# Will this change to a Trainium2 kernel pass its check?

The kernel runs 3 model parts in a row (bertl, olmo1, exaone) on the 8 cores of one Trainium2 chip. It is written with Tile and Bass and kept as a source tree under src/, which a build step joins into one file. The check builds it, runs it in the instruction-level simulator with the race detector on, and compares the outputs with a reference. The source before the change passes.

## The change

~~~diff
--- a/src/bertl/close.py
+++ b/src/bertl/close.py
@@ -1,21 +1,24 @@
 from src.bertl.config import EPS, VECTORS, group, pieces
 from src.common import rows, shares, vectors
-from src.common.order import after, end
-def run(k, name):
-    nc, t, g = k.nc, k.t, group(name)
-    ve, pe = k.ve[3], k.pe[3]
-    bank, sbank = (k.bank[i] for i in ((0, 1) if name == "A" else (3, 4)))
-    z, y0, tmp = (t[f"b_{n}{name}"] for n in ("z", "y0", "st"))
-    got = [t[f"b_g{p}"] for p in pieces(name)]
+from src.common.order import end
+BANKS = {"A": (0, 1), "B": (3, 4)}
+def add(k, name):
+    nc, t, g, pe = k.nc, k.t, group(name), k.pe[3]
+    bank, got = k.bank[BANKS[name][0]], [t[f"b_g{p}"] for p in pieces(name)]
     with k.section(f"b_close{name}") as ends:
         nc.tensor.matmul(bank[:, 0 : g.width], t["ident"][:], t[f"b_x1{name}"][:], start=True, stop=False, skip_group_check=True)
         vectors.add(k, bank, t[f"b_vec{name}"][:, VECTORS.index("b_down"), :], g.parts, g.width)
         pe.up(shares.add(k, bank, g.tok, range(g.parts), g.width, got, begun=True)[1])
-        after(nc.vector, pe)
+        end(ends, pe, bank, *got, t["ident"], t["sel16"], t[f"b_x1{name}"], t[f"b_vec{name}"], t[f"sel{g.parts}"])
+def norm(k, name):
+    t, g, ve = k.t, group(name), k.ve[3]
+    bank, sbank = (k.bank[i] for i in BANKS[name])
+    z, y0, tmp = (t[f"b_{n}{name}"] for n in ("z", "y0", "st"))
+    with k.section(f"b_norm_m{name}") as ends:
         rowz = bank[:, 0 : g.width]
         mean, rstd = rows.stats(k, rowz, g, tmp[:], sbank, EPS)
         rows.apply(k, y0[:], rowz, mean, rstd, t[f"b_g_m{name}"][:], t[f"b_b_m{name}"][:], z[:])
         end(ends, ve, z, y0, tmp, bank, sbank, t[f"b_g_m{name}"], t[f"b_b_m{name}"], t["eps5"])
-        end(ends, pe, *got, t["ident"], t["sel16"], t[g.mean], t[f"b_x1{name}"], t[f"b_vec{name}"], t[f"sel{g.parts}"])
+        end(ends, k.pe[3], t[g.mean])
         end(ends, k.po[2], t["half"])
 
--- a/src/bertl/ffn.py
+++ b/src/bertl/ffn.py
@@ -1,29 +1,31 @@
-from src.bertl.config import group, pieces
+from src.bertl.config import group
 from src.common import shares
 from src.common.base import ACT, P
 from src.common.order import end
-def up(k, name):
+def up(k, name, half):
     nc, t, g = k.nc, k.t, group(name)
     made, done = k.pe[0], k.ac[0]
-    hid, xg, n, blocks = t[f"b_hid{name}"], t[f"b_xg{name}"], 8 * g.tok, g.width // P
-    tiles = [(q * blocks + b, b * P + q * g.tok) for b in range(blocks) for q in range(g.parts)]
-    with k.section(f"b_up{name}") as ends:
+    hid, xg, blocks = t[f"b_hid{name}"], t[f"b_xg{name}{half}"], g.width // P
+    tiles = [(q * blocks + b, (b * g.parts + q) * 32) for b in range(blocks) for q in range(g.parts)]
+    with k.section(f"b_up{name}{half}") as ends:
         for j in range(4):
+            bank = k.bank[j][:, 0:256]
             for i, (kt, at) in enumerate(tiles):
-                ins = nc.tensor.matmul(k.bank[j][:, 0:n], t["b_wup"][:, kt, j::4], xg[:, :, at : at + g.tok], start=i == 0, stop=i == len(tiles) - 1)
+                ins = nc.tensor.matmul(bank, t["b_wup"][:, kt, j::4], xg[:, :, at : at + 32], start=i == 0, stop=i == len(tiles) - 1)
                 if not i and not j:
                     k.pe[1].up(ins)
             made.up(ins)
             nc.scalar.wait_ge(made.sem, j + 1)
-            done.up(nc.scalar.activation(shares.by_piece(hid[:, j, :], g.tok // 16), shares.by_core(k.bank[j][:, 0:n], g.tok // 16), ACT.Gelu_apprx_tanh, bias=t["b_bup"][:, j : j + 1], scale=1.0))
+            done.up(nc.scalar.activation(shares.by_piece(hid[:, j, 256 * half : 256 * half + 256], 2), shares.by_core(bank, 2), ACT.Gelu_apprx_tanh, bias=t["b_bup"][:, j : j + 1], scale=1.0))
         end(ends, done, hid, t["b_bup"], *k.bank[0:4])
         end(ends, made, xg, t["b_wup"])
 def down(k, name, lo, hi):
-    t, g, jobs = k.t, group(name), []
+    t, jobs = k.t, []
     hid = t[f"b_hid{name}"]
-    for h, p in list(enumerate(pieces(name)))[lo:hi]:
+    for n in range(lo, hi):
+        h, c = n // 2, n % 2 * 512
         xs = [hid[:, j, h * P : h * P + P] for j in range(4)]
-        jobs += [(t[f"b_s{p}"], slice(c, c + 512), xs, [t["b_wdn"][:, j, c : c + 512] for j in range(4)]) for c in (0, 512)]
+        jobs.append((t[f"b_s{name}{h}"], slice(c, c + 512), xs, [t["b_wdn"][:, j, c : c + 512] for j in range(4)]))
     banks = [k.bank[i] for i in ((4, 5, 6, 7) if name == "A" else (3, 4, 7))]
     shares.make(k, f"b_down{name}{lo}", jobs, (t["b_wdn"], hid), banks, by_act=name == "B")
 
--- a/src/bertl/out.py
+++ b/src/bertl/out.py
@@ -40,9 +40,10 @@
         end(ends, k.po[2], t["half"])
 def flip(k, name, g):
     t, ve = k.t, k.ve[3]
-    flips, out = [k.bank[i] for i in BANKS[name][2:]], t[f"b_x1t{name}"]
+    flips, outs = [k.bank[i] for i in BANKS[name][2:]], [t[f"b_x1t{name}{h}"] for h in range(g.tok // 32)]
     with k.section(f"b_flip{name}") as ends:
-        rows.flip(k, out, t[f"b_x1{name}"][:], flips, g.width)
-        end(ends, ve, out, *flips)
+        for out, at in zip(outs, rows.flip(k, outs, t[f"b_x1{name}"][:], flips, g.width)):
+            end(ends, ve, out, at=at)
+        end(ends, ve, *flips)
         end(ends, k.pe[3], t[f"b_x1{name}"], t["ident"])
 
--- a/src/bertl/plan.py
+++ b/src/bertl/plan.py
@@ -29,9 +29,8 @@
             (f"b_st{n}", 98 * KB + (0 if a else 64), (P, 12), F32, "b_out", "o_out"),
             (f"b_y0{n}", 204 * KB + (0 if a else 1024), (P, g.width), BF, "b_close", "o_out"),
         ]
-    for n, at, to in (("A", 94 * KB + 512, 51), ("B", 95 * KB + 512, 59)):
-        width = 512 if n == "A" else 256
-        rows += [(f"b_x1t{n}", at, (P, width), BF, "b_out", "b_up"), (f"b_xg{n}", to * KB, (P, 8, width), BF, "b_out", "b_down")]
+    for i, n in enumerate(("A0", "A1", "B0")):
+        rows += [(f"b_x1t{n}", 94 * KB + 512 * (i + 1), (P, 256), BF, "b_out", "b_up"), (f"b_xg{n}", (51 + 4 * i) * KB, (P, 8, 256), BF, "b_out", "b_down")]
     for i, n in enumerate((*pieces("A"), *pieces("B"))):
         rows += [(f"b_{x}{n}", (at + 2 * i) * KB, (P, 1024), BF, "b_attend", last) for x, at, last in (("s", 69, "o_enter"), ("g", 81, "o_out" if n in pieces("B") else "b_close"))]
     return rows
--- a/src/common/rows.py
+++ b/src/common/rows.py
@@ -38,7 +38,7 @@
         ve.up(nc.vector.tensor_scalar(out, scratch, rstd, None, ALU.mult))
     else:
         ve.up(nc.vector.scalar_tensor_tensor(out, scratch, rstd, bias, ALU.mult, ALU.add))
-def flip(k, out, src, banks, width, step=1):
+def flip(k, outs, src, banks, width, step=1):
     nc, t, ve, pe = k.nc, k.t, k.ve[3], k.pe[3]
     n = width // len(banks)
     after(nc.tensor, ve)
@@ -49,7 +49,14 @@
             block = src[:, b::step] if step > 1 else src[:, b * 128 : b * 128 + 128]
             ins = nc.tensor.transpose(to[:, j * 128 : j * 128 + 128], block, t["ident"][:])
         pe.up(ins)
-    for i, bank in enumerate(banks):
-        nc.vector.wait_ge(pe.sem, pe.n - len(banks) + 1 + i)
-        ve.up(nc.vector.tensor_copy(out[:, i * n : i * n + n], bank[:].bitcast(src.dtype)[:, 0:n]))
+    made = []
+    for j, out in enumerate(outs):
+        for i, bank in enumerate(banks):
+            if not j:
+                nc.vector.wait_ge(pe.sem, pe.n - len(banks) + 1 + i)
+            have = bank[:].bitcast(src.dtype)[:, 0:n].rearrange("p (x h i) -> p h x i", h=len(outs), i=32)[:, j]
+            m = n // len(outs)
+            ve.up(nc.vector.tensor_copy(out[:, i * m : i * m + m].rearrange("p (x i) -> p x i", i=32), have))
+        made.append(ve.n)
+    return made
 
--- a/src/olmo1/attend.py
+++ b/src/olmo1/attend.py
@@ -79,7 +79,7 @@
         soft.expo(1)
         nc.scalar.wait_ge(mixed.sem, 2)
         kept.up(nc.scalar.copy(t["o_r"][:], ro))
-        end(ends, made, t["o_ng"], *(t[f"o_raw{n}"] for n in "qkv"), t["swap"], bank[3])
+        end(ends, made, t["o_ng0"], t["o_ng1"], *(t[f"o_raw{n}"] for n in "qkv"), t["swap"], bank[3])
         end(ends, mixed, t["o_qk0"], t["o_qk1"], t["o_v"], t["o_p"], t["o_pT"], t["o_inv"], t["ident"], t["causal"])
         end(ends, soft.exped, *bank[0:2], t["o_sm"])
         end(ends, soft.copied, bank[4])
@@ -94,7 +94,7 @@
         for v in range(2):
             ins = qkv.values(k, 1, v, k.bank[7])
         made.up(ins)
-        end(ends, made, t["o_ng"], *(t[f"o_raw{n}"] for n in "qkv"), k.bank[5], k.bank[7])
+        end(ends, made, t["o_ng1"], *(t[f"o_raw{n}"] for n in "qkv"), k.bank[5], k.bank[7])
 def second(k):
     nc, t, bank = k.nc, k.t, k.bank
     made, raw, turned = k.pe[3], k.ac[3], k.ve[4]
--- a/src/olmo1/enter.py
+++ b/src/olmo1/enter.py
@@ -15,8 +15,10 @@
 def flip(k):
     t, ve = k.t, k.ve[3]
     with k.section("o_enter_flip") as ends:
-        rows.flip(k, t["o_nt"], t["o_n0"][:], [k.bank[5], k.bank[6]], 512, step=4)
-        end(ends, ve, t["o_nt"], k.bank[5], k.bank[6])
+        outs = [t["o_nt0"], t["o_nt1"]]
+        for out, at in zip(outs, rows.flip(k, outs, t["o_n0"][:], [k.bank[5], k.bank[6]], 512, step=4)):
+            end(ends, ve, out, at=at)
+        end(ends, ve, k.bank[5], k.bank[6])
         end(ends, k.pe[3], t["ident"], t["o_n0"])
 def residual(k):
     nc, t = k.nc, k.t
--- a/src/olmo1/out.py
+++ b/src/olmo1/out.py
@@ -1,7 +1,7 @@
 from src.common import rows, shares, vectors
 from src.common.order import after, end
 from src.olmo1.config import EPS, G
-BANKS = {"A": (0, 1, 2, 5), "B": (6, 4, 7, 5)}
+BANKS = {"A": (0, 1, 2, 4), "B": (6, 4, 7, 5)}
 def project(k, name):
     t, jobs, mix = k.t, [], k.t[f"o_mixT{'AB'.index(name)}"]
     for h in range(2):
@@ -36,7 +36,7 @@
     t, ve = k.t, k.ve[3]
     flips, out = [k.bank[i] for i in BANKS[name][2:]], t[f"o_ht{name}"]
     with k.section(f"o_flip{name}") as ends:
-        rows.flip(k, out, t[f"o_h2{name}"][:], flips, 512, step=4)
+        rows.flip(k, [out], t[f"o_h2{name}"][:], flips, 512, step=4)
         end(ends, ve, out, *flips)
         end(ends, k.pe[3], t[f"o_h2{name}"], t["ident"])
 
--- a/src/olmo1/plan.py
+++ b/src/olmo1/plan.py
@@ -6,8 +6,8 @@
     rows += [(f"o_cs{i}", (9 + i) * KB, (P, 4, P), BF, "start", "o_enter") for i in range(2)]
     rows += [("vec_a", 11 * KB, (P, 4, 4), BF, "start", "b_flip"), ("cols", 205 * KB + 512, (P, 16), F32, "b_flip", "b_down")]
     rows += [("o_cst", 194 * KB, (P, 2, 512), BF, "o_enter", "o_qkv")]
-    rows += [("o_n0", 96 * KB, (P, 512), BF, "b_close", "o_enter"), ("o_nt", 97 * KB, (P, 512), BF, "b_close", "o_enter")]
-    rows += [("o_ng", 175 * KB, (P, 8, 512), BF, "o_enter", "o_qkv")]
+    rows += [("o_n0", 96 * KB, (P, 512), BF, "b_close", "o_enter"), *((f"o_nt{i}", 97 * KB + 512 * i, (P, 256), BF, "b_close", "o_enter") for i in range(2))]
+    rows += [(f"o_ng{i}", (175 + 4 * i) * KB, (P, 8, 256), BF, "o_enter", "o_qkv") for i in range(2)]
     rows += [("o_rope", 77 * KB, (P, 4, 2, 256), BF, "o_qkv", "o_attend")]
     rows += [(f"o_qk{h}", (188 + 2 * h) * KB, (P, 2, 512), BF, "o_qkv", "o_attend") for h in range(2)]
     rows += [("o_v", 192 * KB, (P, 4, 256), BF, "o_qkv", "o_attend")]
--- a/src/olmo1/qkv.py
+++ b/src/olmo1/qkv.py
@@ -1,16 +1,16 @@
 from src.common.base import ACT, ALU, P
 from src.olmo1.config import SCALE
-TILES = [(4 * q + b, b * 128 + q * 64) for b in range(4) for q in range(2)]
+TILES = [(4 * q + b, b * 64 + q * 32) for b in range(4) for q in range(2)]
 def project(k, g, h, bank):
     for i, n in enumerate("qk"):
         for j, (kt, at) in enumerate(TILES):
-            w, x = k.t[f"o_raw{n}"][:, kt, 128 * h : 128 * h + 128], k.t["o_ng"][:, :, at + 32 * g : at + 32 * g + 32]
+            w, x = k.t[f"o_raw{n}"][:, kt, 128 * h : 128 * h + 128], k.t[f"o_ng{g}"][:, :, at : at + 32]
             ins = k.nc.tensor.matmul(bank[:, 256 * i : 256 * i + 256], w, x, start=not i and not j, stop=j == 7, skip_group_check=True)
     return ins
 def values(k, g, v, bank):
     for j, (kt, at) in enumerate(TILES):
         for r in range(4):
-            x = k.t["o_ng"][:, 4 * v + r, at + 32 * g : at + 32 * g + 32]
+            x = k.t[f"o_ng{g}"][:, 4 * v + r, at : at + 32]
             to = bank[32 * r : 32 * r + 32, v * 256 : v * 256 + 256]
             ins = k.nc.tensor.matmul(to, x, k.t["o_rawv"][:, kt, :], start=not v and not j, stop=j == 7, skip_group_check=True)
     return ins
--- a/src/schedule.py
+++ b/src/schedule.py
@@ -35,7 +35,7 @@
     bridge(k, 7, 14)
     b_flip.run(k)
     out, got = ({n: [t[f"b_{x}{p}"] for p in pieces(n)] for n in "AB"} for x in "sg")
-    with meeting(k, [*got["A"], *got["B"], t["b_xgA"], t["b_xgB"]], sems=4) as m:
+    with meeting(k, [*got["A"], *got["B"], *(t[f"b_xg{c}"] for c in ("A0", "A1", "B0"))], sems=5) as m:
         b_attend.run(k)
         b_out.project(k, "A")
         scatter(m, 0, got["A"], out["A"])
@@ -44,93 +44,100 @@
         o_tables.columns(k)
         b_out.spread(k, ("g_a", "b_a"))
         b_out.residual(k)
-        e_loads.past(k, "k", 0, 2, gate=(k.pe[0], 1))
         bridge(k, 5, 8)
         b_out.add(k, "A")
         b_out.norm(k, "A", A)
         b_out.add(k, "B")
         b_out.flip(k, "A", A)
-        gather(m, 2, t["b_xgA"][:], t["b_x1tA"][:])
+        for i in range(2):
+            gather(m, 2 + i, t[f"b_xgA{i}"][:], t[f"b_x1tA{i}"][:])
         b_out.norm(k, "B", B)
         b_out.flip(k, "B", B)
-        gather(m, 3, t["b_xgB"][:], t["b_x1tB"][:])
+        gather(m, 4, t["b_xgB0"][:], t["b_x1tB0"][:])
     b_out.spread(k, ("g_m", "b_m"))
     o_fold.run(k, "q")
     bridge(k, 3, 6)
     o_loads.projections(k, "kv", gate=(k.pe[1], 1))
-    e_loads.past(k, "k", 2, 3)
-    with meeting(k, [*got["A"], *got["B"], t["o_ng"]], sems=4) as m:
-        b_ffn.up(k, "A")
-        for i in (0, 2):
-            b_ffn.down(k, "A", i, i + 2)
-            scatter(m, i // 2, got["A"][i : i + 2], out["A"][i : i + 2])
-        b_ffn.up(k, "B")
-        o_fold.run(k, "k")
+    e_loads.past(k, "k", 0, 3)
+    with meeting(k, [*got["A"], t["o_ng0"], t["o_ng1"]], sems=4) as m:
+        b_ffn.up(k, "A", 0)
+        b_ffn.up(k, "A", 1)
+        for i in range(2):
+            b_ffn.down(k, "A", 4 * i, 4 * i + 4)
+            scatter(m, i, got["A"][2 * i : 2 * i + 2], out["A"][2 * i : 2 * i + 2])
+        b_ffn.up(k, "B", 0)
         o_loads.output(k, gate=(k.pe[3], 1))
-        e_loads.past(k, "k", 3, 4)
-        b_close.run(k, "A")
+        o_loads.hidden(k, "g", (0,))
+        b_close.add(k, "A")
         b_ffn.down(k, "B", 0, 1)
+        b_close.norm(k, "A")
+        b_ffn.down(k, "B", 1, 3)
         o_enter.norm(k)
-        b_ffn.down(k, "B", 1, 2)
+        b_ffn.down(k, "B", 3, 4)
         o_enter.flip(k)
-        gather(m, 3, t["o_ng"][:], t["o_nt"][:])
-        scatter(m, 2, got["B"], out["B"])
+        for i in range(2):
+            gather(m, 2 + i, t[f"o_ng{i}"][:], t[f"o_nt{i}"][:])
+    o_fold.run(k, "k")
     o_fold.run(k, "v")
     o_tables.run(k)
     o_enter.residual(k)
-    bridge(k, 7, 24)
+    bridge(k, 7, 16)
 def olmo1(k):
     t = k.t
     o_loads.gain(k)
-    o_loads.hidden(k, "g", range(6), gate=(k.pe[3], 1))
+    o_loads.hidden(k, "g", range(1, 8), gate=(k.pe[3], 1))
     out, got = ({n: [t[f"o_{x}{n}{h}"] for h in range(2)] for n in "AB"} for x in "sg")
     late = {i: o_attend.Late(k, i) for i in (2, 3)}
-    with meeting(k, [*got["A"], *got["B"], t["o_hgA"]], sems=3) as m:
+    share, late_share = ([t[f"b_{x}{p}"] for p in pieces("B")] for x in "sg")
+    with meeting(k, [*got["A"], *got["B"], t["o_hgA"], *late_share], sems=4) as m:
+        scatter(m, 3, late_share, share)
         o_attend.first(k)
         o_out.project(k, "A")
         scatter(m, 0, got["A"], out["A"])
         o_attend.rest(k)
-        e_keys.run(k, 0, 2)
-        o_attend.second(k)
-        e_keys.run(k, 2, 4)
-        late[2].score()
         o_out.spread(k)
-        o_loads.hidden(k, "g", (6, 7), gate=(k.pe[1], 1))
+        e_keys.run(k, 0, 4)
+        e_loads.past(k, "k", 3, 4, gate=(k.pe[1], 1))
         o_out.add(k, "A")
         o_out.norm(k, "A")
         o_out.flip(k, "A")
         gather(m, 2, t["o_hgA"][:], t["o_htA"][:])
-        late[2].turn()
-        b_close.run(k, "B")
-        e_keys.run(k, 4, 6)
-        late[2].mix()
-        e_keys.run(k, 6, 8)
-        late[3].score()
+        b_close.add(k, "B")
+        b_close.norm(k, "B")
+        o_attend.second(k)
+        e_keys.run(k, 4, 8, by_act=True)
         o_loads.hidden(k, "u", range(8), gate=(k.pe[0], 1))
         o_loads.down(k, 2, 8)
         o_ffn.gates(k, 0, 1)
+        late[2].score()
+        o_ffn.gates(k, 1, 3)
+        late[2].turn()
+        late[3].score()
+        o_ffn.gates(k, 3, 4)
+        late[2].mix()
         late[3].turn()
-        o_ffn.gates(k, 1, 2)
+        o_ffn.gates(k, 4, 5)
         late[3].mix()
-        o_ffn.gates(k, 2, 3)
+        o_ffn.gates(k, 5, 6)
         o_out.project(k, "B")
         scatter(m, 1, got["B"], out["B"])
     y0 = {n: k.nc.dram_tensor(f"y0{n}", [8, 128, g.width], BF) for n, g in GROUPS}
-    o_ffn.gates(k, 3, 7)
+    o_ffn.gates(k, 6, 8)
     e_attend.clear(k)
+    o_ffn.ups(k, 0, 3)
     o_out.add(k, "B")
     o_loads.down(k, 0, 2)
     e_loads.queries(k)
     e_loads.past(k, "v", 0, 4)
     with meeting(k, [t["o_hgB"], *y0.values()]) as m:
-        o_ffn.gates(k, 7, 8)
+        o_ffn.ups(k, 3, 4)
         o_out.norm(k, "B")
-        o_ffn.ups(k, 0, 2)
+        o_ffn.ups(k, 4, 6)
         o_out.flip(k, "B")
         gather(m, 0, t["o_hgB"][:], t["o_htB"][:])
         for i, n in enumerate("AB"):
             gather(m, 1 + i, y0[n][:, :, :], t[f"b_y0{n}"][:])
-        o_ffn.ups(k, 2, 8)
+        o_ffn.ups(k, 6, 8)
     store_y0(k, y0)
 def shares_of(k, name):
     return ([[k.t[f"o_d{x}{name}{h}{i}"] for h in range(2)] for i in range(3)] for x in "sg")
@@ -182,30 +189,31 @@
     e_out.add_norm(k, "a", True)
     o_ffn.gate_up(k, "B", 13, 14)
     e_out.flip(k)
-    o_ffn.gate_up(k, "B", 14, 15)
+    o_ffn.gate_up(k, "B", 14, 16)
     e_ffn.run(k)
-    o_ffn.gate_up(k, "B", 15, 16)
     send, recv = shares_of(k, "B")
     with meeting(k, [*sum(recv, []), t["e_parts1"], t["o_allA"], *(t[f"o_allB{i}"] for i in range(3))], sems=8) as m:
+        o_ffn.down(k, "B", 0)
+        scatter(m, 0, recv[0], send[0])
+        send_rows(k, m, 4)
+        store_rows(k, "A")
+        o_ffn.down(k, "B", 1)
+        scatter(m, 1, recv[1], send[1])
         e_out.partial(k, "m", [f"e_wd{i}" for i in range(4)], "e_hid")
         gather_rows(m, 3, t["e_parts1"][:], t["e_part"][:])
-        send_rows(k, m, 4)
-        store_rows(k, "A")
-        o_ffn.down(k, "B", 0)
-        scatter(m, 0, recv[0], send[0])
-        e_out.total(k, "m", "e_parts1")
-        o_ffn.down(k, "B", 1)
-        scatter(m, 1, recv[1], send[1])
-        e_out.add_norm(k, "m", False)
         o_close.run(k, "B", (0,))
+        send_rows(k, m, 5, 0)
+        store_rows(k, "B", 0)
         o_ffn.down(k, "B", 2)
         scatter(m, 2, recv[2], send[2])
+        o_close.run(k, "B", (1,))
+        send_rows(k, m, 6, 1)
+        store_rows(k, "B", 1)
+        e_out.total(k, "m", "e_parts1")
+        e_out.add_norm(k, "m", False)
+        o_close.run(k, "B", (2,))
+        send_rows(k, m, 7, 2)
         for q in range(4):
             k.stores.put(k.outs[2][:, q * 512 : q * 512 + 512], t["e_xb"][32 * q : 32 * q + 16, :])
-        send_rows(k, m, 5, 0)
-        store_rows(k, "B", 0)
-        for i in (1, 2):
-            o_close.run(k, "B", (i,))
-            send_rows(k, m, 5 + i, i)
-            store_rows(k, "B", i)
+        store_rows(k, "B", 2)
 
~~~

## Review

The diff re-splits gathered tiles and reorders sections in src/schedule.py, src/bertl and src/olmo1. It moves the bertl B scatter into the olmo1 meeting as index 3. Where does src/olmo1/plan.py place o_n0, o_nt, o_ng and the tiles that are live while the moved bertl B shares are still waiting?

~~~text
$ cat -n src/olmo1/plan.py | sed -n '1,43p'
1	from src.common.arena import KB
2	from src.common.base import BF, F32, P
3	def table():
4	    rows = [(f"o_raw{n}", at * KB, (P, 16, 256), BF, first, "o_qkv") for n, at, first in (("q", 155, "start"), ("k", 139, "b_up"), ("v", 147, "b_up"))]
5	    rows += [("o_fold", 163 * KB, (P, 4, 256), F32, "b_out", "b_down")]
6	    rows += [(f"o_cs{i}", (9 + i) * KB, (P, 4, P), BF, "start", "o_enter") for i in range(2)]
7	    rows += [("vec_a", 11 * KB, (P, 4, 4), BF, "start", "b_flip"), ("cols", 205 * KB + 512, (P, 16), F32, "b_flip", "b_down")]
8	    rows += [("o_cst", 194 * KB, (P, 2, 512), BF, "o_enter", "o_qkv")]
9	    rows += [("o_n0", 96 * KB, (P, 512), BF, "b_close", "o_enter"), ("o_nt", 97 * KB, (P, 512), BF, "b_close", "o_enter")]
10	    rows += [("o_ng", 175 * KB, (P, 8, 512), BF, "o_enter", "o_qkv")]
11	    rows += [("o_rope", 77 * KB, (P, 4, 2, 256), BF, "o_qkv", "o_attend")]
12	    rows += [(f"o_qk{h}", (188 + 2 * h) * KB, (P, 2, 512), BF, "o_qkv", "o_attend") for h in range(2)]
13	    rows += [("o_v", 192 * KB, (P, 4, 256), BF, "o_qkv", "o_attend")]
14	    rows += [("o_p", 184 * KB, (P, 2, 2, 512), BF, "o_attend", "o_attend"), ("o_pT", 163 * KB, (P, 2, 2, 512), BF, "o_attend", "o_attend")]
15	    rows += [(f"o_mixT{i}", (198 + i) * KB, (P, 2, 256), BF, "o_attend", "o_out") for i in range(2)]
16	    rows += [("o_r", 201 * KB, (P, 2, 256), BF, "o_attend", "o_attend")]
17	    rows += [("o_sm", 205 * KB + 704, (P, 2, 4), F32, "o_attend", "o_attend"), ("o_inv", 205 * KB + 736, (P, 2, 2), BF, "o_attend", "o_attend")]
18	    rows += [("o_st0", 205 * KB + 768, (P, 12), F32, "b_close", "o_enter")]
19	    rows += [("o_wo", 131 * KB, (P, 2, 2048), BF, "b_out", "o_out")]
20	    for n, x, at in (("A", "s", (123, 127)), ("A", "g", (107, 111)), ("B", "s", (147, 151)), ("B", "g", (99, 103))):
21	        rows += [(f"o_{x}{n}{h}", at[h] * KB, (P, 2048), BF, "o_attend", "o_out") for h in range(2)]
22	    rows += [(f"o_wg{i}", (35 + 4 * i) * KB, (P, 2, 1024), BF, "o_qkv", "o_upB") for i in range(8)]
23	    rows += [(f"o_wu{i}", (67 + 4 * i) * KB, (P, 2, 1024), BF, "o_ffnA", "o_upB") for i in range(8)]
24	    rows += [(f"o_wd{j}", (99 + 4 * j) * KB, (P, 2048), BF, "o_ffnA", "o_downB") for j in range(8)]
25	    rows += [("o_gm", 183 * KB, (P, 512), BF, "o_attend", "o_out"), ("o_vec", 200 * KB, (4, 512), BF, "o_qkv", "o_out"), ("o_hid", 131 * KB, (P, 8, 256), BF, "o_ffnA", "o_downB")]
26	    rows += [("o_u", 196 * KB, (P, 512), F32, "o_out", "e_keys")]
27	    rows += [("o_sgA", 163 * KB, (P, 8, 256), BF, "o_ffnA", "o_ffnA")]
28	    rows += [("o_sg", 163 * KB, (P, 2, 256), BF, "o_closeA", "o_upB")]
29	    for i, n in enumerate("AB"):
30	        rows += [
31	            (f"o_yd{n}", (202 + i) * KB, (P, 512), BF, "o_enter", "o_out"),
32	            (f"o_x1{n}", (175 + 2 * i) * KB, (P, 512), F32, "o_out", "o_close" + n),
33	            (f"o_h2{n}", (179 + i) * KB, (P, 512), BF, "o_out", "o_ffnA"),
34	            (f"o_ht{n}", (181 + i) * KB, (P, 512), BF, "o_out", "o_ffnA"),
35	            (f"o_hg{n}", (184 if i else 167) * KB, (P, 8, 512), BF, "e_keys" if i else "o_out", "o_upB" if i else "o_ffnA"),
36	            (f"o_st{n}", 205 * KB + 832 + 64 * i, (P, 12), F32, "o_out", "o_out"),
37	        ]
38	    rows += [("o_y1A", 164 * KB, (P, 512), BF, "o_closeA", "end"), ("o_allA", 51 * KB, (P, 8, 512), BF, "o_downB", "end")]
39	    for i in range(3):
40	        rows += [(f"o_allB{i}", (59 + 8 * i) * KB, (P, 8, 512), BF, "o_downB", "end"), (f"o_y1B{i}", (83 + i) * KB, (P, 512), BF, "o_downB", "end")]
41	        for n, first, last in (("A", "o_ffnA", "o_closeA"), ("B", "o_downB", "o_closeB")):
42	            rows += [(f"o_d{x}{n}{h}{i}", (base + 4 * h + (0, 2, 3)[i]) * KB, (P, 512 if i else 1024), BF, first, last) for x, base in (("s", 135), ("g", 143)) for h in range(2)]
43	    return rows
~~~

The olmo1 plan showed o_rope at 77 KB from o_qkv on; the bertl plan's rows in the diff showed b_s from 69 KB to o_enter, so the B share may be sent later than its life. The diff also puts bank 4 for bank 5 in the A row of src/olmo1/out.py and moves o_out.spread. Which banks do the sections of out.py use?

~~~text
$ cat -n src/olmo1/out.py | sed -n '1,41p'
1	from src.common import rows, shares, vectors
2	from src.common.order import after, end
3	from src.olmo1.config import EPS, G
4	BANKS = {"A": (0, 1, 2, 5), "B": (6, 4, 7, 5)}
5	def project(k, name):
6	    t, jobs, mix = k.t, [], k.t[f"o_mixT{'AB'.index(name)}"]
7	    for h in range(2):
8	        xs = [mix[:, i, h * 128 : h * 128 + 128] for i in range(2)]
9	        jobs += [(t[f"o_s{name}{h}"], slice(c, c + 512), xs, [t["o_wo"][:, i, c : c + 512] for i in range(2)]) for c in range(0, 2048, 512)]
10	    banks = [k.bank[i] for i in ((0, 1, 2, 4) if name == "A" else (3, 4, 5, 7))]
11	    shares.make(k, f"o_project{name}", jobs, (mix, t["o_wo"]), banks)
12	def add(k, name):
13	    nc, t, made = k.nc, k.t, k.pe[1]
14	    bank, got = k.bank[BANKS[name][0]], [t[f"o_g{name}{h}"] for h in range(2)]
15	    with k.section(f"o_add{name}") as ends:
16	        nc.tensor.matmul(bank[:], t["ident"][:], t[f"o_yd{name}"][:], start=True, stop=False, skip_group_check=True)
17	        made.up(shares.add(k, bank, G.tok, range(4), G.width, got, begun=True)[1])
18	        end(ends, made, bank, t["ident"], t["sel16"], t[f"o_yd{name}"], *got)
19	def spread(k):
20	    vectors.spread(k, "o_spread", [(k.t["o_gm"], k.t["o_vec"], k.t["o_vec"][:], G.parts)], (7,))
21	def norm(k, name):
22	    nc, t = k.nc, k.t
23	    ve, kept = k.ve[3], k.ac[3]
24	    bank, sbank = (k.bank[i] for i in BANKS[name][:2])
25	    x1, h2, tmp = (t[f"o_{n}{name}"] for n in ("x1", "h2", "st"))
26	    with k.section(f"o_norm{name}") as ends:
27	        mean, rstd = rows.stats(k, bank[:], G, tmp[:], sbank, EPS)
28	        rows.apply(k, h2[:], bank[:], mean, rstd, t["o_gm"][:], None, t["o_u"][:])
29	        after(nc.scalar, ve)
30	        kept.up(nc.scalar.copy(x1[:], bank[:]))
31	        end(ends, ve, h2, tmp, sbank, t["o_u"], t["o_gm"], t["eps6"])
32	        end(ends, kept, x1, bank)
33	        end(ends, k.pe[3], t["mean4"])
34	        end(ends, k.po[2], t["half"])
35	def flip(k, name):
36	    t, ve = k.t, k.ve[3]
37	    flips, out = [k.bank[i] for i in BANKS[name][2:]], t[f"o_ht{name}"]
38	    with k.section(f"o_flip{name}") as ends:
39	        rows.flip(k, out, t[f"o_h2{name}"][:], flips, 512, step=4)
40	        end(ends, ve, out, *flips)
41	        end(ends, k.pe[3], t[f"o_h2{name}"], t["ident"])
~~~

out.py line 20 spreads into bank 7, and the new b_close B uses bank 3. Which tiles and banks do second and the Late steps use, now that gates and the load of o_wu stand before the first Late step?

~~~text
$ cat -n src/olmo1/attend.py | sed -n '98,159p'
98	def second(k):
99	    nc, t, bank = k.nc, k.t, k.bank
100	    made, raw, turned = k.pe[3], k.ac[3], k.ve[4]
101	    with k.section("o_second") as ends:
102	        for h in range(2):
103	            qkv.keep(k, bank[3 + 2 * h], h, raw)
104	            after(nc.tensor, raw)
105	            made.up(qkv.swap(k, bank[3 + 2 * h], h))
106	        raw.up(nc.scalar.copy(t["o_v"][:, 2:4, :], bank[7][:].rearrange("p (t c) -> p t c", t=2)))
107	        for h in range(2):
108	            nc.vector.wait_ge(raw.sem, 2 + 2 * h)
109	            if h:
110	                after(nc.vector, turned)
111	            qkv.turn(k, 1, h, bank[3 + 2 * h], h, turned, (made.sem, 1 + h))
112	        end(ends, made, t["swap"])
113	        end(ends, raw, t["o_v"], bank[7])
114	        end(ends, turned, t["o_rope"], t["o_cst"], t["o_qk0"], t["o_qk1"], bank[3], bank[5])
115	class Late:
116	    def __init__(self, k, i):
117	        self.k, self.i = k, i
118	        self.a, self.b, self.to = ((3, 5, 4), (3, 5, 7))[i - 2]
119	        scores = [k.bank[j][:, 0 : (i + 1) * P].unsqueeze(1) for j in (self.a, self.b)]
120	        self.soft = Softmax(k, lambda u: (i + 1) * P, lambda u: scores, [k.bank[self.to]], k.t["o_p"], k.t["o_sm"], k.t["o_inv"][:, i - 2 : i - 1, :])
121	        self.po, self.ro = (k.bank[j][:].rearrange("p (h c) -> p h c", h=2) for j in (6, 2))
122	    def score(self):
123	        k, t, soft = self.k, self.k.t, self.soft
124	        with k.section(f"o_score{self.i}") as ends:
125	            score(k, soft, 0, self.i)
126	            soft.best(0)
127	            soft.expo(0)
128	            soft.inverse(0)
129	            end(ends, soft.scored, t["o_qk0"], t["o_qk1"], t["ident"], t["causal"])
130	            end(ends, soft.exped, k.bank[self.a], k.bank[self.b], t["o_p"], t["o_sm"])
131	            end(ends, soft.recip, t["o_sm"], t["o_inv"])
132	    def turn(self):
133	        k, t, soft = self.k, self.k.t, self.soft
134	        with k.section(f"o_turn{self.i}") as ends:
135	            soft.turn(0, wait=False)
136	            copy(k, soft, 0, self.i)
137	            end(ends, soft.flipped, t["o_p"], t["ident"])
138	            end(ends, soft.copied, t["o_pT"], k.bank[self.to])
139	    def mix(self):
140	        k, t, nc = self.k, self.k.t, self.k.nc
141	        mixed, kept, scaled = k.pe[2], k.ac[1], k.ve[3]
142	        last = self.i == 3
143	        with k.section(f"o_mix{self.i}") as ends:
144	            if last:
145	                for h in range(2):
146	                    for u in range(2):
147	                        ins = nc.tensor.matmul(self.ro[:, h, u * P : (u + 1) * P], t["o_inv"][:, u, h : h + 1].to_broadcast([P, P]), t["ident"][:], start=True, stop=True, skip_group_check=True)
148	                mixed.up(ins)
149	                nc.scalar.wait_ge(mixed.sem, 1)
150	                kept.up(nc.scalar.copy(t["o_r"][:], self.ro))
151	                end(ends, kept, k.bank[2])
152	                end(ends, mixed, t["o_inv"], t["ident"])
153	            mix(k, None, 0, self.i, self.po, mixed)
154	            end(ends, mixed, t["o_v"], t["o_pT"], k.bank[6])
155	            if last:
156	                nc.vector.wait_ge(kept.sem, 1)
157	                nc.vector.wait_ge(mixed.sem, 2)
158	                scale(k, 1, self.po, scaled)
159	                end(ends, scaled, t["o_mixT1"], t["o_r"], k.bank[6])
~~~

attend.py lines 101 to 112 showed second reading banks 3, 5 and 7, while out.py line 20 spreads into bank 7 and the new b_close B uses bank 3. The olmo1 plan has both o_pT and o_sgA at 163 KB. Which part of o_pT do the Late steps write and read in the first lines of attend.py, against the columns of o_sgA that gates writes?

~~~text
$ cat -n src/olmo1/attend.py | sed -n '1,25p'
1	from src.common.base import ACT, ALU, P
2	from src.common.order import after, end
3	from src.common.shares import by_core, by_piece
4	from src.common.softmax import Softmax
5	from src.olmo1 import qkv
6	def score(k, soft, u, i):
7	    nc, t = k.nc, k.t
8	    lo, m = i * P, (i + 1) * P
9	    for h in range(2):
10	        to, qk = soft.head(u, h), t[f"o_qk{h}"]
11	        nc.tensor.matmul(to, qk[:, 0, lo:m], qk[:, 1, 0:m], start=True, stop=False)
12	        ins = nc.tensor.matmul(to[:, lo:m], t["ident"][:], t["causal"][:], start=False, stop=True)
13	    soft.scored.up(ins)
14	def mix(k, soft, u, i, po, count):
15	    if soft:
16	        k.nc.tensor.wait_ge(*soft.copied_at(u))
17	    for h in range(2):
18	        for j in range(i + 1):
19	            ins = k.nc.tensor.matmul(po[:, h, i % 2 * P : i % 2 * P + P], k.t["o_v"][:, j, h * P : (h + 1) * P], k.t["o_pT"][:, i % 2, h, j * P : (j + 1) * P], start=j == 0, stop=j == i, skip_group_check=True)
20	    count.up(ins)
21	def copy(k, soft, u, i):
22	    soft.copy(u, k.t["o_pT"][:, i % 2, :, 0 : (i + 1) * P].rearrange("p h (j c) -> p h j c", c=P))
23	def scale(k, g, po, count):
24	    for h in range(2):
25	        count.up(k.nc.vector.tensor_tensor(by_piece(k.t[f"o_mixT{g}"][:, h, :], 2), by_core(po[:, h, :], 2), by_core(k.t["o_r"][:, h, :], 2), ALU.mult))
~~~

The lines of attend.py name the columns of o_pT. The other side: which columns of o_sgA do gates and ups write and read in src/olmo1/ffn.py?

~~~text
$ cat -n src/olmo1/ffn.py | sed -n '1,36p'
1	from src.common import shares
2	from src.common.base import ACT, ALU, P
3	from src.common.order import after, end
4	from src.common.shares import by_core, by_piece
5	from src.olmo1.config import PARTS
6	TILES = [(4 * q + b, b * P + q * 32) for b in range(4) for q in range(4)]
7	def project(k, name, n, j, bank):
8	    for i, (kt, at) in enumerate(TILES):
9	        w = k.t[f"o_w{n}{kt // 2}"][:, kt % 2, j * P : (j + 1) * P]
10	        ins = k.nc.tensor.matmul(bank[:, 0:256], w, k.t[f"o_hg{name}"][:, :, at : at + 32], start=i == 0, stop=i == 15)
11	    return ins
12	def gates(k, lo, hi):
13	    nc, t = k.nc, k.t
14	    made, acted = k.pe[0], k.ac[0]
15	    with k.section(f"o_gates{lo}") as ends:
16	        for j in range(lo, hi):
17	            if j >= lo + 4:
18	                nc.tensor.wait_ge(acted.sem, j - lo - 3)
19	            made.up(project(k, "A", "g", j, k.bank[j % 4]))
20	            nc.scalar.wait_ge(made.sem, j - lo + 1)
21	            acted.up(nc.scalar.activation(t["o_sgA"][:, j, :], k.bank[j % 4][:, 0:256], ACT.Silu))
22	        end(ends, made, *(t[f"o_wg{i}"] for i in range(8)), t["o_hgA"])
23	        end(ends, acted, t["o_sgA"], *(k.bank[j % 4] for j in range(lo, min(hi, lo + 4))))
24	def ups(k, lo, hi):
25	    nc, t = k.nc, k.t
26	    made, done = k.pe[0], k.ve[0]
27	    with k.section(f"o_ups{lo}") as ends:
28	        for j in range(lo, hi):
29	            if j >= lo + 4:
30	                nc.tensor.wait_ge(done.sem, j - lo - 3)
31	            made.up(project(k, "A", "u", j, k.bank[j % 4]))
32	            nc.vector.wait_ge(made.sem, j - lo + 1)
33	            done.up(nc.vector.tensor_tensor(by_piece(t["o_hid"][:, j, :], 2), by_core(k.bank[j % 4][:, 0:256], 2), by_core(t["o_sgA"][:, j, :], 2), ALU.mult))
34	        end(ends, made, t["o_hgA"], *(t[f"o_wu{i}"] for i in range(8)))
35	        end(ends, done, t["o_sgA"], t["o_hid"], *(k.bank[j % 4] for j in range(lo, min(hi, lo + 4))))
36	def gate_up(k, name, lo, hi):
~~~

ffn.py shows the gate columns. Into which bank and columns does vectors.spread write, given the argument (7,) of o_out.spread?

~~~text
$ cat -n src/common/vectors.py | sed -n '1,17p'
1	from src.common.order import end
2	SEL = {2: "sel2", 4: "sel4"}
3	def add(k, bank, rows, parts, width):
4	    return k.nc.tensor.matmul(bank[:, 0:width], k.t[SEL[parts]][:], rows, start=False, stop=False, skip_group_check=True)
5	def spread(k, name, jobs, banks):
6	    nc, made, done = k.nc, k.pe[2], k.ac[2]
7	    with k.section(name) as ends:
8	        for i, (dst, src, rows, parts) in enumerate(jobs):
9	            bank, width = k.bank[banks[i % len(banks)]], dst.shape[1]
10	            if i >= len(banks):
11	                nc.tensor.wait_ge(done.sem, i - len(banks) + 1)
12	            made.up(nc.tensor.matmul(bank[:, 0:width], k.t[SEL[parts]][:], rows, start=True, stop=True))
13	            nc.scalar.wait_ge(made.sem, i + 1)
14	            done.up(nc.scalar.copy(dst[:], bank[:, 0:width]))
15	            end(ends, done, dst)
16	            end(ends, made, src, k.t[SEL[parts]])
17	        end(ends, done, *(k.bank[b] for b in banks[: len(jobs)]))
~~~

vectors.py line 12 showed the spread starting a matmul in bank 7; attend.py line 22 puts late[2] in o_pT half 0, and ffn.py line 21 puts gates 0 to 3 in the same first 2 KB at 163 KB. Where do the docs handle reads of overlapping tensors?

~~~text
$ grep -rnE '[Oo]verlap|stale|another tensor|uninit|unwritten|alloc_sbuf_tensor_at' docs
(library or docs, not printed)
~~~

The docs grep pointed to docs/trainium-docs/programming-models/02-tile.md lines 154 to 160 on aliases placed at shared bytes and on listed semaphores. What do those lines require of aliases such as o_sgA and o_pT?

~~~text
$ cat -n docs/trainium-docs/programming-models/02-tile.md | sed -n '140,185p'
(library or docs, not printed)
~~~

Line 154 of 02-tile.md, on sections with done=, says that in code outside such a section's body, and where a body begins and ends, Tile keeps tensors that alloc_sbuf_tensor_at put on common bytes under different names in order, as it would overlapping uses of a single tensor; so the late[2] turn between gates and ups likely builds. Does the simulator then reject a read of o_sgA bytes that o_pT has written, or does it compute on with them?

~~~text
$ grep -rnE '(overwritten|clobbered|written|owned|reused|killed|freed) by|no longer (hold|own|valid)|use.after.free|belongs? to (a|an)other|shadow|[Ii]nvalid read|other tensor|different tensor' lib/concourse
(library or docs, not printed)
~~~

The library grep pointed to bass_interp.py line 2868, which mentions a shadow-init step. What do the declarations and comments on ShadowMemory in lib/concourse say that it tracks, bytes or tensors?

~~~text
$ grep -rnE 'ShadowMemory|shadow_memory|memory safety|mem(ory)?_?[Ss]an|[Uu]ninitialized (read|memory)|ShadowState|stale read|StaleRead|UninitRead' lib/concourse
(library or docs, not printed)
~~~

The grep pointed to lib/concourse/bass_interp_rust.pyi lines 444 to 446, 897 and 898, the last two of which give a core's memory model one shadow for SBUF and one for PSUM. Does that class track which tensor last wrote each byte, so that a read of o_sgA after o_pT would stop the run?

~~~text
$ cat -n lib/concourse/bass_interp_rust.pyi | sed -n '436,500p'
(library or docs, not printed)
~~~

bass_interp_rust.pyi lines 443 to 463 showed a last-writer record per byte, where a read of bytes last written through another tensor raises by default. Does soft.copy in src/common/softmax.py write the o_pT view it is handed?

~~~text
$ grep -rnE 'def |nc\.(vector|scalar|gpsimd|tensor)|copy|out' src/common/softmax.py
3:    def __init__(self, k, width, scores, tbank, p, sm, inv, by_act=()):
10:    def copied_at(self, u):
13:    def head(self, u, h):
16:    def room(self, u):
18:            self.k.nc.tensor.wait_ge(self.exped.sem, 2 * u - 2)
19:    def best(self, u):
21:        nc.vector.wait_ge(self.scored.sem, u + 1)
23:            nc.vector.wait_ge(self.exped.sem, 2 * u - 2)
26:            at = self.maxed.up(nc.vector.tensor_reduce(self.sm[:, u % 2, h : h + n], x, X, ALU.max, negate=True))
29:    def expo(self, u):
32:            nc.scalar.wait_ge(self.flipped.sem, u - 1)
33:            nc.scalar.wait_ge(self.recip.sem, u - 1)
35:            nc.scalar.wait_ge(self.maxed.sem, self.max_at[u, h])
37:            self.exped.up(nc.scalar.activation(self.p[:, u % 2, h, 0:m], self.head(u, h), ACT.Exp, bias=self.sm[:, u % 2, h : h + 1], scale=1.0, accum_out=sums))
38:    def inverse(self, u):
40:        nc.vector.wait_ge(self.exped.sem, 2 * u + 2)
42:            self.recip.up(nc.vector.reciprocal(self.inv[:, u, :], self.sm[:, u % 2, 2:4]))
43:    def turn(self, u, wait=True):
46:            nc.tensor.wait_ge(self.exped.sem, 2 * u + 2)
48:            nc.tensor.wait_ge(*self.copied_at(u - 2))
52:                ins = nc.tensor.transpose(bank[:, h * m + j : h * m + j + P], self.p[:, u % 2, h, j : j + P], self.k.t["ident"][:])
54:    def copy(self, u, out):
58:            nc.scalar.wait_ge(self.flipped.sem, u + 1)
59:            self.copied_act.up(nc.scalar.copy(out, src))
61:            nc.vector.wait_ge(self.flipped.sem, u + 1)
62:            self.copied.up(nc.vector.tensor_copy(out, src))
63:    def spread(self, out, u, h):
64:        lhs = self.inv[:, u, h : h + 1].to_broadcast([P, out.shape[0]])
65:        return self.k.nc.tensor.matmul(out, lhs, self.k.t["ident"][:], start=True, stop=True, skip_group_check=True)
~~~

softmax.py lines 54 to 62 showed soft.copy writing the view it is handed, so late[2].turn writes o_pT half 0 through line 22 of src/olmo1/attend.py. This should fire the hazard at 163 KB, and the clobber of banks 3 and 7 should fire too. Which failure does the check report for the changed kernel?

## Verdict

1. The change moves second and late[2].score behind o_out.spread and b_close B, and late[2] and late[3].score behind the first gates.
2. Memory: src/olmo1/plan.py lines 14 and 27 place o_pT and o_sgA at 163 KB. gates writes column j at 512·j (ffn.py 21). late[2] uses o_pT[:, 0], bytes 0 to 2047, and late[3] uses the half from 2048 (attend.py 19, 22). Before, late[2] ended ahead of gates, and gates 0 to 2 stayed below 2048.
3. Now late[2].turn overwrites columns that gates 0 to 2 wrote. gates(3, 4) then writes 1536 to 2047, and late[2].mix reads o_pT 1536 to 1791 (1024 + 256·2, 128 columns). gates(4, 5) writes 2048 to 2559 before late[3].mix. Tile orders such aliases at the edges of these sections (02-tile.md, line 154), so it likely builds. By default the simulator's per-byte record raises on a read of bytes whose latest writer was another tensor: bad read, first at late[2].mix.
4. Banks: second reads banks 3, 5, 7 (attend.py 103 to 111). o_out.spread overwrites bank 7 and b_close.add B bank 3 first. These are single tensors, so this alone gives wrong values, later than the stop.
5. Still open: the share send over o_rope at 77 KB, likely ordered as an alias, and the exaone tail, not read.

Forecast: bad read.

## The check

~~~text
tile_stack_bertl_olmo1_exaone.py: 41 modules, 1795 lines
E   concourse.bass_interp.WorkerFailure: Worker process crashed during simulation: 1 (exit code 1), 2 (exit code 1), 3 (exit code 1), 4 (exit code 1), 5 (exit code 1), 6 (exit code 1), 7 (exit code 1), 8 (exit code 1)
E   Worker 1 raised RuntimeError: Attempt to read data for sbuf tensor timed_kernel/o_pT_198 (id: 111) accessed memory that's potentially conflicting with
E     - timed_kernel/o_sgA_242 (debug: Some(OpDebugInfo(OpDebugInfoData { op_name: None, tensorizer_id: None, filename: Some("tile_stack_bertl_olmo1_exaone.py"), lineno: Some(32), bass_funcname: Some("common_arena__Arena.place"), kernel_name: Some("test_tile_stack_bertl_olmo1_exaone:timed_kernel"), 
E    [len(self.mem_ids) = 258]
E   caused by RuntimeError: in instruction I-2569: OpDebugInfo(OpDebugInfoData { op_name: None, tensorizer_id: None, filename: Some("tile_stack_bertl_olmo1_exaone.py"), lineno: Some(1135), bass_funcname: Some("olmo1_attend__mix"), kernel_name: Some("test_tile_stack_bertl_olmo1_exaone:timed_kernel"), 
E   (The other workers' errors are in this exception's `raised`, and on stderr.)
1 failed
~~~

## Finding the cause

The run named o_pT read in the mix of src/olmo1/attend.py over bytes of o_sgA, as worked out before. A new place for o_sgA must stay free until the last ups. What do the changed lines of src/schedule.py put between the gates and the end of the olmo1 meetings?

~~~text
$ cat -n src/schedule.py | sed -n '82,142p'
82	    o_tables.run(k)
83	    o_enter.residual(k)
84	    bridge(k, 7, 16)
85	def olmo1(k):
86	    t = k.t
87	    o_loads.gain(k)
88	    o_loads.hidden(k, "g", range(1, 8), gate=(k.pe[3], 1))
89	    out, got = ({n: [t[f"o_{x}{n}{h}"] for h in range(2)] for n in "AB"} for x in "sg")
90	    late = {i: o_attend.Late(k, i) for i in (2, 3)}
91	    share, late_share = ([t[f"b_{x}{p}"] for p in pieces("B")] for x in "sg")
92	    with meeting(k, [*got["A"], *got["B"], t["o_hgA"], *late_share], sems=4) as m:
93	        scatter(m, 3, late_share, share)
94	        o_attend.first(k)
95	        o_out.project(k, "A")
96	        scatter(m, 0, got["A"], out["A"])
97	        o_attend.rest(k)
98	        o_out.spread(k)
99	        e_keys.run(k, 0, 4)
100	        e_loads.past(k, "k", 3, 4, gate=(k.pe[1], 1))
101	        o_out.add(k, "A")
102	        o_out.norm(k, "A")
103	        o_out.flip(k, "A")
104	        gather(m, 2, t["o_hgA"][:], t["o_htA"][:])
105	        b_close.add(k, "B")
106	        b_close.norm(k, "B")
107	        o_attend.second(k)
108	        e_keys.run(k, 4, 8, by_act=True)
109	        o_loads.hidden(k, "u", range(8), gate=(k.pe[0], 1))
110	        o_loads.down(k, 2, 8)
111	        o_ffn.gates(k, 0, 1)
112	        late[2].score()
113	        o_ffn.gates(k, 1, 3)
114	        late[2].turn()
115	        late[3].score()
116	        o_ffn.gates(k, 3, 4)
117	        late[2].mix()
118	        late[3].turn()
119	        o_ffn.gates(k, 4, 5)
120	        late[3].mix()
121	        o_ffn.gates(k, 5, 6)
122	        o_out.project(k, "B")
123	        scatter(m, 1, got["B"], out["B"])
124	    y0 = {n: k.nc.dram_tensor(f"y0{n}", [8, 128, g.width], BF) for n, g in GROUPS}
125	    o_ffn.gates(k, 6, 8)
126	    e_attend.clear(k)
127	    o_ffn.ups(k, 0, 3)
128	    o_out.add(k, "B")
129	    o_loads.down(k, 0, 2)
130	    e_loads.queries(k)
131	    e_loads.past(k, "v", 0, 4)
132	    with meeting(k, [t["o_hgB"], *y0.values()]) as m:
133	        o_ffn.ups(k, 3, 4)
134	        o_out.norm(k, "B")
135	        o_ffn.ups(k, 4, 6)
136	        o_out.flip(k, "B")
137	        gather(m, 0, t["o_hgB"][:], t["o_htB"][:])
138	        for i, n in enumerate("AB"):
139	            gather(m, 1 + i, y0[n][:, :, :], t[f"b_y0{n}"][:])
140	        o_ffn.ups(k, 6, 8)
141	    store_y0(k, y0)
142	def shares_of(k, name):
~~~

The schedule lines give the order of the gates, the late steps and the loads. Which lines of src/ place something at 135 to 151 KB, or read o_sgA, so that 139 KB can be judged as its new place?

~~~text
$ grep -rnE 'o_sgA|13[0-9] \* KB|14[0-9] \* KB|o_raw|e_wg|o_dsA|base \+|at \* KB' src
src/olmo1/plan.py:4:    rows = [(f"o_raw{n}", at * KB, (P, 16, 256), BF, first, "o_qkv") for n, at, first in (("q", 155, "start"), ("k", 139, "b_up"), ("v", 147, "b_up"))]
src/olmo1/plan.py:19:    rows += [("o_wo", 131 * KB, (P, 2, 2048), BF, "b_out", "o_out")]
src/olmo1/plan.py:25:    rows += [("o_gm", 183 * KB, (P, 512), BF, "o_attend", "o_out"), ("o_vec", 200 * KB, (4, 512), BF, "o_qkv", "o_out"), ("o_hid", 131 * KB, (P, 8, 256), BF, "o_ffnA", "o_downB")]
src/olmo1/plan.py:27:    rows += [("o_sgA", 163 * KB, (P, 8, 256), BF, "o_ffnA", "o_ffnA")]
src/olmo1/plan.py:42:            rows += [(f"o_d{x}{n}{h}{i}", (base + 4 * h + (0, 2, 3)[i]) * KB, (P, 512 if i else 1024), BF, first, last) for x, base in (("s", 135), ("g", 143)) for h in range(2)]
src/olmo1/fold.py:5:    raw = t[f"o_raw{n}"]
src/olmo1/ffn.py:21:            acted.up(nc.scalar.activation(t["o_sgA"][:, j, :], k.bank[j % 4][:, 0:256], ACT.Silu))
src/olmo1/ffn.py:23:        end(ends, acted, t["o_sgA"], *(k.bank[j % 4] for j in range(lo, min(hi, lo + 4))))
src/olmo1/ffn.py:33:            done.up(nc.vector.tensor_tensor(by_piece(t["o_hid"][:, j, :], 2), by_core(k.bank[j % 4][:, 0:256], 2), by_core(t["o_sgA"][:, j, :], 2), ALU.mult))
src/olmo1/ffn.py:35:        end(ends, done, t["o_sgA"], t["o_hid"], *(k.bank[j % 4] for j in range(lo, min(hi, lo + 4))))
src/olmo1/loads.py:11:    k.stream.feed("o_raw", [(k.t[f"o_raw{n}"], [(k.t[f"o_raw{n}"][:].rearrange("p (q b) c -> p q (b c)", q=4), by_four(k.ins[f"olmo1_w_{n}"]))]) for n in names], gate=gate)
src/olmo1/attend.py:82:        end(ends, made, t["o_ng0"], t["o_ng1"], *(t[f"o_raw{n}"] for n in "qkv"), t["swap"], bank[3])
src/olmo1/attend.py:97:        end(ends, made, t["o_ng1"], *(t[f"o_raw{n}"] for n in "qkv"), k.bank[5], k.bank[7])
src/olmo1/qkv.py:7:            w, x = k.t[f"o_raw{n}"][:, kt, 128 * h : 128 * h + 128], k.t[f"o_ng{g}"][:, :, at : at + 32]
src/olmo1/qkv.py:15:            ins = k.nc.tensor.matmul(to, x, k.t["o_rawv"][:, kt, :], start=not v and not j, stop=j == 7, skip_group_check=True)
src/bertl/plan.py:10:        rows += [(f"b_v{b}", 132 * KB + 768 * b, (P, 3, P), BF, "b_qkv", "b_attend")]
src/bertl/plan.py:11:        rows += [(f"b_r{b}", 145 * KB + 512 + 768 * b, (P, 384), BF, "b_attend", "b_attend")]
src/bertl/plan.py:12:        rows += [(f"b_pT{b}", 136 * KB + 512 + 4608 * b, (P, 2, 3, 384), BF, "b_attend", "b_attend")]
src/bertl/plan.py:13:    rows += [("b_p", 133 * KB + 512, (P, 2, 2, 384), BF, "b_attend", "b_attend"), ("b_sm", 192 * KB + 512, (P, 2, 4), F32, "b_attend", "b_attend"), ("b_inv", 192 * KB + 544, (P, 6, 2), BF, "b_attend", "b_attend")]
src/bertl/plan.py:14:    rows += [("b_wo", 147 * KB, (P, 1024), BF, "start", "b_out")]
src/schedule.py:171:        e_loads.columns(k, "e_wg", "exaone_w_gate")
src/common/arena.py:18:            self.k.t[name] = self.k.nc.alloc_sbuf_tensor_at(name, list(shape), dtype, offset=self.base + at)
src/exaone/plan.py:8:    rows += [(f"e_w{n}", at * KB, (P, 16, m), BF, "o_ffnA", "e_qkv") for n, at, m in (("q", 151, 256), ("k", 159, 64), ("v", 161, 64))]
src/exaone/plan.py:10:    rows += [("e_wg", 135 * KB, (P, 16, 512), BF, "e_qkv", "e_ffn"), *((f"e_wu{i}", (151 + 4 * i if i < 3 else 19) * KB, (P, 4, 512), BF, "e_attend" if i < 3 else "e_out", "e_ffn") for i in range(4))]
src/exaone/ffn.py:12:                    w = t["e_wg"][:, kt, :] if n == "g" else t[f"e_wu{kt // 4}"][:, kt % 4, :]
src/exaone/ffn.py:20:        end(ends, pe, t["e_wg"], *(t[f"e_wu{i}"] for i in range(4)), t["e_x1h"])
~~~

The grep lists the placements near 139 KB. Bank 6 could serve against the second fault if it is free: which sections over src/ use bank 6 or bank 7 in the olmo1 part?

~~~text
$ grep -rnE 'BANKS|bank\[6\]|bank\[7\]|\(6, |\(5, 6|, 6\)|, 7\)|\(7,\)' src
src/olmo1/enter.py:19:        for out, at in zip(outs, rows.flip(k, outs, t["o_n0"][:], [k.bank[5], k.bank[6]], 512, step=4)):
src/olmo1/enter.py:21:        end(ends, ve, k.bank[5], k.bank[6])
src/olmo1/attend.py:33:    po, ro = (bank[i][:].rearrange("p (h c) -> p h c", h=2) for i in (6, 2))
src/olmo1/attend.py:44:        nc.tensor.wait_ge(turned.sem, 6)
src/olmo1/attend.py:52:        nc.tensor.wait_ge(raw.sem, 6)
src/olmo1/attend.py:89:        end(ends, scaled, t["o_mixT0"], t["o_r"], bank[6])
src/olmo1/attend.py:95:            ins = qkv.values(k, 1, v, k.bank[7])
src/olmo1/attend.py:97:        end(ends, made, t["o_ng1"], *(t[f"o_raw{n}"] for n in "qkv"), k.bank[5], k.bank[7])
src/olmo1/attend.py:106:        raw.up(nc.scalar.copy(t["o_v"][:, 2:4, :], bank[7][:].rearrange("p (t c) -> p t c", t=2)))
src/olmo1/attend.py:113:        end(ends, raw, t["o_v"], bank[7])
src/olmo1/attend.py:118:        self.a, self.b, self.to = ((3, 5, 4), (3, 5, 7))[i - 2]
src/olmo1/attend.py:121:        self.po, self.ro = (k.bank[j][:].rearrange("p (h c) -> p h c", h=2) for j in (6, 2))
src/olmo1/attend.py:154:            end(ends, mixed, t["o_v"], t["o_pT"], k.bank[6])
src/olmo1/attend.py:159:                end(ends, scaled, t["o_mixT1"], t["o_r"], k.bank[6])
src/olmo1/out.py:4:BANKS = {"A": (0, 1, 2, 4), "B": (6, 4, 7, 5)}
src/olmo1/out.py:10:    banks = [k.bank[i] for i in ((0, 1, 2, 4) if name == "A" else (3, 4, 5, 7))]
src/olmo1/out.py:14:    bank, got = k.bank[BANKS[name][0]], [t[f"o_g{name}{h}"] for h in range(2)]
src/olmo1/out.py:20:    vectors.spread(k, "o_spread", [(k.t["o_gm"], k.t["o_vec"], k.t["o_vec"][:], G.parts)], (7,))
src/olmo1/out.py:24:    bank, sbank = (k.bank[i] for i in BANKS[name][:2])
src/olmo1/out.py:37:    flips, out = [k.bank[i] for i in BANKS[name][2:]], t[f"o_ht{name}"]
src/bertl/close.py:4:BANKS = {"A": (0, 1), "B": (3, 4)}
src/bertl/close.py:7:    bank, got = k.bank[BANKS[name][0]], [t[f"b_g{p}"] for p in pieces(name)]
src/bertl/close.py:15:    bank, sbank = (k.bank[i] for i in BANKS[name])
src/bertl/ffn.py:29:    banks = [k.bank[i] for i in ((4, 5, 6, 7) if name == "A" else (3, 4, 7))]
src/bertl/attend.py:19:    soft = Softmax(k, lambda u: 384, lambda u: [b[:, 0:384].unsqueeze(1) for b in bank[1 + u % 2 * 2 : 3 + u % 2 * 2]], [bank[0], bank[7]], t["b_p"], t["b_sm"], t["b_inv"], by_act=(1, 3))
src/bertl/attend.py:25:    po, ro = (bank[5], bank[1]), (bank[6], bank[2])
src/bertl/attend.py:48:        made.up(project(k, "k", 0, bank[6]))
src/bertl/attend.py:55:        made.up(flip(k, 5, bank[6][:].bitcast(BF)))
src/bertl/attend.py:56:        made.up(values(k, 0, bank[7]))
src/bertl/attend.py:62:        made.up(project(k, "q", 1, bank[6]))
src/bertl/attend.py:71:        made.up(values(k, 1, bank[6]))
src/bertl/attend.py:103:        keep_x(nc.vector, nc.vector.tensor_copy, out_ve, 5, bank[6])
src/bertl/attend.py:143:        end(ends, out_ac, t["b_bk"], bank[2], bank[6])
src/bertl/attend.py:145:        end(ends, soft.copied, bank[0], bank[7])
src/bertl/attend.py:146:        end(ends, soft.copied_act, bank[0], bank[7])
src/bertl/out.py:4:BANKS = {"A": (0, 1, 2, 7), "B": (6, 4, 5)}
src/bertl/out.py:9:            bank, own = k.bank[BANKS[name][0]], slice(0, 64) if name == "A" else slice(64, 96)
src/bertl/out.py:20:    shares.make(k, f"b_project{name}", jobs, (t["b_mixT"], t["b_wo"]), [k.bank[i] for i in (1, 2, 3, 7)])
src/bertl/out.py:23:    bank, got = k.bank[BANKS[name][0]], [t[f"b_g{p}"] for p in pieces(name)]
src/bertl/out.py:32:    bank, sbank = (k.bank[i] for i in BANKS[name][:2])
(57 lines in all)
~~~

The bank grep prints 40 of its 57 lines, none of them from src/exaone. The tail of src/schedule.py was not read before the verdict: in what order do its sections and row sends now stand?

~~~text
$ cat -n src/schedule.py | sed -n '142,219p'
142	def shares_of(k, name):
143	    return ([[k.t[f"o_d{x}{name}{h}{i}"] for h in range(2)] for i in range(3)] for x in "sg")
144	def store_y0(k, y0):
145	    for n, g in GROUPS:
146	        for i in range(g.tok // 32):
147	            at = 256 + 256 * i if n == "A" else 0
148	            for q in range(g.parts):
149	                out = k.outs[0][at : at + 256, q * g.width : (q + 1) * g.width].rearrange("(r i) c -> r i c", i=32)
150	                lo = q * g.tok + 32 * i
151	                k.stores.put(out, y0[n][:, lo : lo + 32, :])
152	def send_rows(k, m, i, part=None):
153	    name, rows = ("o_allA", slice(0, 128)) if part is None else (f"o_allB{part}", o_close.rows_of((part,)))
154	    gather(m, i, k.t[name][rows, :, :], o_close.target(k, "A" if part is None else "B", part)[rows, :])
155	def store_rows(k, name, part=None):
156	    for q in range(4) if part is None else PARTS[part]:
157	        dst = k.outs[1][:, q * 512 : q * 512 + 512].rearrange("(n r i) c -> n i r c", n=2, i=32)["AB".index(name)]
158	        k.stores.put(dst, k.t["o_allA" if part is None else f"o_allB{part}"][32 * q : 32 * q + 32, :, :])
159	def group_b(k):
160	    t = k.t
161	    send, recv = shares_of(k, "A")
162	    with meeting(k, [*sum(recv, []), t["e_xr"], t["e_parts0"]], sems=5) as m:
163	        for i in range(3):
164	            o_ffn.down(k, "A", i)
165	            scatter(m, i, recv[i], send[i])
166	        o_ffn.gate_up(k, "B", 0, 3)
167	        o_close.run(k, "A", (0, 1, 2))
168	        gather_rows(m, 3, t["e_xr"][:], t["o_y1A"][:])
169	        e_loads.output(k, gate=(k.pe[3], 1))
170	        e_loads.gains(k)
171	        e_loads.columns(k, "e_wg", "exaone_w_gate")
172	        o_ffn.gate_up(k, "B", 3, 6)
173	        e_qkv.enter(k)
174	        e_qkv.run(k)
175	        e_loads.up(k, 0, 3)
176	        o_ffn.gate_up(k, "B", 6, 7)
177	        e_attend.turn(k)
178	        e_attend.scores(k)
179	        o_ffn.gate_up(k, "B", 7, 9)
180	        e_attend.flip(k)
181	        e_attend.mix(k)
182	        e_out.partial(k, "a", ["e_wo0", "e_wo1"], "e_mT")
183	        gather_rows(m, 4, t["e_parts0"][:], t["e_part"][:])
184	    e_loads.up(k, 3, 4, gate=(k.pe[3], 1))
185	    e_loads.down(k, 0, 4)
186	    o_ffn.gate_up(k, "B", 9, 12)
187	    e_out.total(k, "a", "e_parts0")
188	    o_ffn.gate_up(k, "B", 12, 13)
189	    e_out.add_norm(k, "a", True)
190	    o_ffn.gate_up(k, "B", 13, 14)
191	    e_out.flip(k)
192	    o_ffn.gate_up(k, "B", 14, 16)
193	    e_ffn.run(k)
194	    send, recv = shares_of(k, "B")
195	    with meeting(k, [*sum(recv, []), t["e_parts1"], t["o_allA"], *(t[f"o_allB{i}"] for i in range(3))], sems=8) as m:
196	        o_ffn.down(k, "B", 0)
197	        scatter(m, 0, recv[0], send[0])
198	        send_rows(k, m, 4)
199	        store_rows(k, "A")
200	        o_ffn.down(k, "B", 1)
201	        scatter(m, 1, recv[1], send[1])
202	        e_out.partial(k, "m", [f"e_wd{i}" for i in range(4)], "e_hid")
203	        gather_rows(m, 3, t["e_parts1"][:], t["e_part"][:])
204	        o_close.run(k, "B", (0,))
205	        send_rows(k, m, 5, 0)
206	        store_rows(k, "B", 0)
207	        o_ffn.down(k, "B", 2)
208	        scatter(m, 2, recv[2], send[2])
209	        o_close.run(k, "B", (1,))
210	        send_rows(k, m, 6, 1)
211	        store_rows(k, "B", 1)
212	        e_out.total(k, "m", "e_parts1")
213	        e_out.add_norm(k, "m", False)
214	        o_close.run(k, "B", (2,))
215	        send_rows(k, m, 7, 2)
216	        for q in range(4):
217	            k.stores.put(k.outs[2][:, q * 512 : q * 512 + 512], t["e_xb"][32 * q : 32 * q + 16, :])
218	        store_rows(k, "B", 2)
~~~

In the printed lines of the bank grep, no section that schedule lines 95 to 116 run uses bank 6; plan.py line 42 puts the o_dsA tiles from 135 KB on, one of them at 139 KB, and the o_ffn.down and scatter for A, schedule lines 163 to 165, stand after the last ups, line 140. Do rows.stats and rows.apply work in the split b_close.norm, where the counts start at 0?

~~~text
$ cat -n src/common/rows.py | sed -n '1,62p'
1	from dataclasses import dataclass
2	from src.common.base import ALU
3	from src.common.consts import EPS
4	from src.common.order import after
5	@dataclass(frozen=True)
6	class Group:
7	    tok: int
8	    parts: int
9	    width: int
10	    @property
11	    def mean(self):
12	        return f"mean{self.parts}"
13	def stats(k, z, g, tmp, bank, eps):
14	    nc, t, ve, pe, po = k.nc, k.t, k.ve[3], k.pe[3], k.po[2]
15	    st, mv, m, r, sq = tmp[:, 0:6], tmp[:, 6:8], tmp[:, 8:10], tmp[:, 10:11], tmp[:, 11:12]
16	    ve.up(nc.vector.bn_stats(st, z))
17	    after(nc.vector, ve)
18	    ve.up(nc.vector.bn_aggr(mv, st))
19	    after(nc.vector, ve)
20	    ve.up(nc.vector.scalar_tensor_tensor(mv[:, 1:2], mv[:, 0:1], mv[:, 0:1], mv[:, 1:2], ALU.mult, ALU.add))
21	    after(nc.tensor, ve)
22	    pe.up(nc.tensor.matmul(bank[:, 0:2], t[g.mean][:], mv, start=True, stop=True))
23	    after(nc.vector, pe)
24	    ve.up(nc.vector.tensor_tensor(m, bank[:, 0:2], t[eps][:], ALU.add))
25	    after(nc.vector, ve)
26	    ve.up(nc.vector.tensor_tensor(sq, m[:, 0:1], m[:, 0:1], ALU.mult))
27	    after(nc.vector, ve)
28	    ve.up(nc.vector.tensor_scalar(r, m[:, 1:2], sq, EPS[eps], ALU.subtract, ALU.max))
29	    after(nc.gpsimd, ve)
30	    po.up(nc.gpsimd.tensor_tensor(r, r, t["half"][:], ALU.pow))
31	    return m[:, 0:1], r
32	def apply(k, out, z, mean, rstd, gain, bias, scratch):
33	    nc, ve = k.nc, k.ve[3]
34	    ve.up(nc.vector.scalar_tensor_tensor(scratch, z, mean, gain, ALU.subtract, ALU.mult))
35	    after(nc.vector, ve)
36	    after(nc.vector, k.po[2])
37	    if bias is None:
38	        ve.up(nc.vector.tensor_scalar(out, scratch, rstd, None, ALU.mult))
39	    else:
40	        ve.up(nc.vector.scalar_tensor_tensor(out, scratch, rstd, bias, ALU.mult, ALU.add))
41	def flip(k, outs, src, banks, width, step=1):
42	    nc, t, ve, pe = k.nc, k.t, k.ve[3], k.pe[3]
43	    n = width // len(banks)
44	    after(nc.tensor, ve)
45	    for i, bank in enumerate(banks):
46	        to = bank[:].bitcast(src.dtype)
47	        for j in range(n // 128):
48	            b = i * n // 128 + j
49	            block = src[:, b::step] if step > 1 else src[:, b * 128 : b * 128 + 128]
50	            ins = nc.tensor.transpose(to[:, j * 128 : j * 128 + 128], block, t["ident"][:])
51	        pe.up(ins)
52	    made = []
53	    for j, out in enumerate(outs):
54	        for i, bank in enumerate(banks):
55	            if not j:
56	                nc.vector.wait_ge(pe.sem, pe.n - len(banks) + 1 + i)
57	            have = bank[:].bitcast(src.dtype)[:, 0:n].rearrange("p (x h i) -> p h x i", h=len(outs), i=32)[:, j]
58	            m = n // len(outs)
59	            ve.up(nc.vector.tensor_copy(out[:, i * m : i * m + m].rearrange("p (x i) -> p x i", i=32), have))
60	        made.append(ve.n)
61	    return made
~~~

rows.py shows the counts of the split norm. Do shares.make and shares.add fit the new job lists of b_ffn.down and the split b_close.add?

~~~text
$ cat -n src/common/shares.py | sed -n '1,30p'
1	from src.common.order import end
2	def by_core(x, n):
3	    return x.rearrange("p (s c i) -> p s c i", c=n, i=16)
4	def by_piece(x, n):
5	    return x.rearrange("p (c s i) -> p s c i", c=n, i=16)
6	def make(k, name, jobs, tensors, banks, by_act=False):
7	    nc, freed = k.nc, []
8	    made, by_ve, by_ac = k.pe[2], k.ve[1], k.ac[1]
9	    with k.section(name) as ends:
10	        for n, (out, cols, xs, ws) in enumerate(jobs):
11	            bank = banks[n % len(banks)]
12	            if n >= len(banks):
13	                nc.tensor.wait_ge(*freed[n - len(banks)])
14	            for j, (x, w) in enumerate(zip(xs, ws)):
15	                ins = nc.tensor.matmul(bank[:], x, w, start=j == 0, stop=j == len(xs) - 1)
16	            at = made.up(ins)
17	            engine, copy, by = (nc.scalar, nc.scalar.copy, by_ac) if by_act or n % 2 == 0 else (nc.vector, nc.vector.tensor_copy, by_ve)
18	            engine.wait_ge(made.sem, at)
19	            freed.append((by.sem, by.up(copy(out[:, cols], bank[:]))))
20	            end(ends, by, out, bank)
21	        end(ends, made, *tensors)
22	def add(k, bank, tok, parts, width, pieces, begun, at=0):
23	    first = None
24	    for h, x in enumerate(pieces):
25	        sel = k.t["sel16"][:, 48 - 16 * h : 48 - 16 * h + tok]
26	        for q in parts:
27	            to = bank[q * tok : (q + 1) * tok, 0:width]
28	            ins = k.nc.tensor.matmul(to, sel, x[:, (q - at) * width : (q - at + 1) * width], start=not begun and h == 0, stop=h == len(pieces) - 1, skip_group_check=True)
29	            first = first or ins
30	    return first, ins
~~~

rows.py and shares.py showed the split close working from counts of 0 and the new job lists fitting their banks, so those two add nothing to the fault. Does the kernel pass once o_sgA has bytes apart from o_pT, and banks 3 and 7 keep the values that second reads?

The message names o_pT, read in the mix of src/olmo1/attend.py on bytes of o_sgA; src/olmo1/plan.py lines 14 and 27 place both at 163 KB. The change's o_ffn.gates(k, 3, 4), line 116 of src/schedule.py, writes column 3, bytes 1536 to 2047, between late[2].turn and late[2].mix, and gates(4, 5) does the like to late[3]. At 139 KB, o_rawk is last read in rest and o_dsA starts after the last ups. The same delay of second leaves q, k and v in banks 3, 5 and 7, while o_out.spread starts a matmul in bank 7 and b_close.add B in bank 3. Bank 6 is free between first and late[2].mix, so both go there.

~~~diff
--- a/src/bertl/close.py
+++ b/src/bertl/close.py
@@ -1,7 +1,7 @@
 from src.bertl.config import EPS, VECTORS, group, pieces
 from src.common import rows, shares, vectors
 from src.common.order import end
-BANKS = {"A": (0, 1), "B": (3, 4)}
+BANKS = {"A": (0, 1), "B": (6, 4)}
 def add(k, name):
     nc, t, g, pe = k.nc, k.t, group(name), k.pe[3]
     bank, got = k.bank[BANKS[name][0]], [t[f"b_g{p}"] for p in pieces(name)]
--- a/src/olmo1/out.py
+++ b/src/olmo1/out.py
@@ -17,7 +17,7 @@
         made.up(shares.add(k, bank, G.tok, range(4), G.width, got, begun=True)[1])
         end(ends, made, bank, t["ident"], t["sel16"], t[f"o_yd{name}"], *got)
 def spread(k):
-    vectors.spread(k, "o_spread", [(k.t["o_gm"], k.t["o_vec"], k.t["o_vec"][:], G.parts)], (7,))
+    vectors.spread(k, "o_spread", [(k.t["o_gm"], k.t["o_vec"], k.t["o_vec"][:], G.parts)], (6,))
 def norm(k, name):
     nc, t = k.nc, k.t
     ve, kept = k.ve[3], k.ac[3]
--- a/src/olmo1/plan.py
+++ b/src/olmo1/plan.py
@@ -24,7 +24,7 @@
     rows += [(f"o_wd{j}", (99 + 4 * j) * KB, (P, 2048), BF, "o_ffnA", "o_downB") for j in range(8)]
     rows += [("o_gm", 183 * KB, (P, 512), BF, "o_attend", "o_out"), ("o_vec", 200 * KB, (4, 512), BF, "o_qkv", "o_out"), ("o_hid", 131 * KB, (P, 8, 256), BF, "o_ffnA", "o_downB")]
     rows += [("o_u", 196 * KB, (P, 512), F32, "o_out", "e_keys")]
-    rows += [("o_sgA", 163 * KB, (P, 8, 256), BF, "o_ffnA", "o_ffnA")]
+    rows += [("o_sgA", 139 * KB, (P, 8, 256), BF, "e_keys", "e_keys")]
     rows += [("o_sg", 163 * KB, (P, 2, 256), BF, "o_closeA", "o_upB")]
     for i, n in enumerate("AB"):
         rows += [
~~~

The read of o_pT in late[2].mix should find its own bytes, and second should find q, k and v in banks 3, 5 and 7. The check will likely pass; the part least read is the exaone tail, where another fault could still show.

~~~text
tile_stack_bertl_olmo1_exaone.py: 41 modules, 1795 lines
Relative error of output 0 in the simulator: 3.572e-03
Relative error of output 1 in the simulator: 6.363e-03
Relative error of output 2 in the simulator: 9.200e-03
1 passed
~~~

The fix was run again with one part left out at a time (lines of the changed kernel):
- src/bertl/close.py:4: needed; without it: E   AssertionError: relative error 1.809072e-01 > 2e-2 in output 1
- src/olmo1/out.py:20: needed; without it: E   AssertionError: relative error 4.437585e-01 > 2e-2 in output 1
- src/olmo1/plan.py:27: needed; without it: E   concourse.bass_interp.WorkerFailure: Worker process crashed during simulation: 1 (exit code 1), 2 (exit code 1), 3 (exit code 1), 4 (exit code 1), 5 (exit code 1), 6 (exit code 1), 7 (exit code 1)

## Why

In src/olmo1/plan.py, o_pT and o_sgA both lay at 163 KB. The change ran gates(3, 4) between late[2].turn and late[2].mix, so column 3 of o_sgA overwrote bytes of o_pT's first half; gates(4, 5) did the like to late[3]. The first run stopped at a read of o_pT in olmo1_attend__mix, naming o_sgA; it does not show which step was reading. Delaying second also let o_out.spread write bank 7 and b_close.add B bank 3 before second read them. With o_sgA at 139 KB and both writers in bank 6, the check passed; leaving out either bank edit failed output 1, and leaving out the move crashed workers. Here the check passed where the values in o_pT and banks 3 and 7 stayed untouched until their last read, and failed where another section overwrote some earlier.

Read before the verdict: src/olmo1/plan.py:1-43, src/olmo1/out.py:1-41, src/olmo1/attend.py:98-159, src/olmo1/attend.py:1-25, src/olmo1/ffn.py:1-36, src/common/vectors.py:1-17, docs/trainium-docs/programming-models/02-tile.md:140-185, lib/concourse/bass_interp_rust.pyi:436-500.
